# Will this change to a Trainium2 kernel pass its check?

The kernel runs 3 model parts in a row (swinl, fnetl, tinyllama) on the 8 cores of one Trainium2 chip. It is written with Tile and Bass and kept as a source tree under src/, which a build step joins into one file. The check builds it, runs it in the instruction-level simulator with the race detector on, and compares the outputs with a reference. The source before the change passes.

## The change

~~~diff
--- a/src/common/arena.py
+++ b/src/common/arena.py
@@ -8,7 +8,7 @@
     "w_mlp2": 16384,
     "w_l3": 69632,
     "out": 9216,
-    "x2": 23392,
+    "x2": 27488,
 }
 class Arena:
     def __init__(self, nc):
--- a/src/schedule.py
+++ b/src/schedule.py
@@ -94,6 +94,7 @@
     ln_mid.transposed(k)
     ln_mid.send(k, "c")
     ln_mid.to_channels(k)
+    k.rank_act = nc.scalar.partition_id()
     warm(k, 14, 7, hot(k, "w_v"))
     ln_mid.send(k, "d", k.at["h2cg"])
     k.stream.pieces(2, k.at["h2cg"], k.at["x1_1"], *(k.at[f"mix_got{m}_sent"] for m in range(3)))
@@ -145,36 +146,37 @@
     warm(k, 2, 7, hot(k))
     tokens.add(k, "red2_2", 2, 6)
     tokens.second(k, (2,), (6,), (lambda: warm(k, 2, 7, hot(k)), lambda: mlp.critical_rows(k, 2)))
+    k.pool.wait(*(k.at[f"partd{i}"] for i in range(3)))
     tokens.send_transposed(k, "z", t["y1o"][:, 2, :], 2, k.at["y1o2"], 7, k.dve)
     k.stream.until("w_dn3_3", k.at["z_sent"])
-    for i in range(3):
-        mlp.send(k, "d", i)
     ln_mid.send(k, "e")
     inputs.squares(k)
     fnetl_mlp.up(k, 0, 2, (2, 3))
     inputs.transposed(k)
     inputs.scale(k, 6)
+    for i in range(3):
+        mlp.reduce(k, i, k.at["z"])
 def last_part(k):
     down.second_half(k)
     tokens.send_rows(k, 2)
-    k.rank, k.rank_act = k.nc.sync.partition_id(), k.nc.scalar.partition_id()
+    k.rank = k.nc.sync.partition_id()
 def tinyllama(k):
     gate_up.matmuls(k, range(4))
     fnetl_mlp.down(k, 0, 0, 6, (k.act, k.act))
     fnetl_mlp.send(k, 0)
-    mlp.finish(k, "d", 2, ((32, 64), (64, 80)), k.at["y0c0"], k.at["y0c1"])
-    mlp.send_rows(k, k.at["y0c1"], k.at["y0d1"])
     down.pad(k)
     gate_up.matmuls(k, range(4, 8))
     fnetl_mlp.down(k, 1, 0, 6, (k.act, k.act))
     fnetl_mlp.send(k, 1)
+    mlp.finish_d(k, k.at["y0c0"], k.at["y0c1"])
+    mlp.send_rows(k, k.at["y0c1"], k.at["y0d"])
     mlp.up(k, "e", (2, 3, 6))
     gate_up.matmuls(k, range(8, 12))
     gate_up.matmuls(k, range(12, 16), (0,))
     gate_up.silu(k, 0)
     for i in range(2):
         mlp.down(k, "e", i, (2, 6)[i], (k.dve, k.act))
-        mlp.send(k, "e", i)
+        mlp.send(k, i)
     gate_up.matmuls(k, range(12, 16), (1,))
     gate_up.silu(k, 1)
     gate_up.transpose(k, 0, 1)
@@ -185,9 +187,9 @@
     for a in range(2):
         tokens.add(k, f"red2_{a}", a, 2 + a)
     tokens.second(k, (0, 1), (2, 3), (lambda: last_part(k), lambda: down.sums(k)))
-    mlp.finish(k, "e", 0, ((0, 32),))
+    mlp.finish_e(k, 0)
     for a in range(2):
         tokens.send_rows(k, a)
-    mlp.send_last_rows(k, k.at["y0e1"])
+    mlp.send_last_rows(k, k.at["y0e_rows"])
     down.finish(k)
 
--- a/src/swinl/ln_mid.py
+++ b/src/swinl/ln_mid.py
@@ -55,6 +55,9 @@
         k.act.wait(k.pe.mark(nc.tensor.matmul(out, lhsT=t["ones"][:], rhs=t["b_dn1"][:, 384 * n : 384 * n + 384], start=False, stop=True, skip_group_check=True)))
         dst = t["x1c"][64:128, :].rearrange("p (s j b) -> p j s b", s=8, b=16)[:, 3 * n : 3 * n + 3]
         k.at[f"x1c{n}"] = copy(k, k.act, dst, out[64:128, :].rearrange("p (j s b) -> p j s b", s=8, b=16))
-        k.give([k.at[f"x1c{n}"]], n)
     k.exchange.send("x1o", t["x1o"][:], t["x1c"][80:128, :], k.at["x1c0"], k.at["x1c1"], rearrange="R (a b) (S c) -> S (R b) a c", sizes={"a": 3, "S": 8})
+    for n in range(2):
+        k.act.wait(k.at["xn2_0"], k.at["xn2_1"])
+        k.at["x1b"] = copy(k, k.act, t["x1"][:, 384 * n : 384 * n + 384], k.arena.bank(n)[:, :384])
+        k.give([k.at["x1b"]], n)
 
--- a/src/swinl/mlp.py
+++ b/src/swinl/mlp.py
@@ -58,25 +58,28 @@
         if j % 2:
             dst, src = (t[name][:, j - 1 : j + 1, :].rearrange("p k r -> p (k r)") for name in ("redc", "partc"))
             k.exchange.send(f"redc{j // 2}", dst, src, done[-2:], rearrange="R (S b) f -> S (R b) f")
-def send(k, batch, i, *after):
-    dst, src = (k.t[name + batch][:, i, :] for name in ("red", "part"))
-    k.exchange.send(f"red{batch}{i}", dst, src, k.at[f"part{batch}{i}"], *after, rearrange="R (S b) f -> S (R b) f")
-def finish(k, batch, b0, rows, *after):
+def reduce(k, i, *after):
+    g = BATCHES["d"][0] + i
+    k.exchange.send(f"redd{i}", k.t["reds"][16 * g : 16 * g + 16, :], k.t["partd"][:, i, :], *after, reduce="R (S b) f -> S b f", op=OP.add)
+def finish_d(k, *after):
+    k.dve.wait(k.at["x1b"], *(k.at[f"redd{i}_sent"] for i in range(3)), *after)
+    for rows in (slice(32, 64), slice(64, 80)):
+        k.at["y0d"] = k.dve.mark(k.nc.vector.tensor_tensor(out=k.t["y0"][rows, :], in0=k.t["reds"][rows, :], in1=k.t["x1"][rows, :], op=OP.add))
+def send(k, i):
+    dst, src = (k.t[name][:, i, :] for name in ("rede", "parte"))
+    k.exchange.send(f"rede{i}", dst, src, k.at[f"parte{i}"], rearrange="R (S b) f -> S (R b) f")
+def finish_e(k, b0):
     nc, t = k.nc, k.t
-    lo, hi = BATCHES[batch]
     k.take(b0, b0 + 1)
     for n in range(2):
         c, out = slice(384 * n, 384 * n + 384), k.arena.bank(b0 + n)[:, :384]
-        nc.tensor.matmul(out, lhsT=t["ones"][:], rhs=t["b_dn1"][:, c], start=True, stop=False)
-        for g in range(lo, hi):
-            k.pe.wait(k.at[f"red{batch}{g - lo}"])
+        for g in range(2):
+            k.pe.wait(k.at[f"rede{g}"])
             at = 128 - 16 * g
-            inst = nc.tensor.matmul(out, lhsT=t["wsel"][:, at : at + 128], rhs=t["red" + batch][:, g - lo, c], start=False, stop=g == hi - 1)
-        k.dve.wait(k.pe.mark(inst), k.at["x1s1"], *after)
-        for r0, r1 in rows:
-            done = k.dve.mark(nc.vector.tensor_tensor(out=t["y0"][r0:r1, c], in0=out[r0:r1, :], in1=t["x1"][r0:r1, c], op=OP.add))
-        k.give([done], b0 + n)
-        k.at[f"y0{batch}{n}"] = done
+            inst = nc.tensor.matmul(out, lhsT=t["wsel"][:, at : at + 128], rhs=t["rede"][:, g, c], start=g == 0, stop=g == 1)
+        k.dve.wait(k.pe.mark(inst), k.at["x1b"])
+        k.at["y0e_rows"] = k.dve.mark(nc.vector.tensor_tensor(out=t["y0"][:32, c], in0=out[:32, :], in1=t["x1"][:32, c], op=OP.add))
+        k.give([k.at["y0e_rows"]], b0 + n)
 def critical_rows(k, b0):
     nc, t = k.nc, k.t
     k.take(b0, b0 + 1)
--- a/src/swinl/plan.py
+++ b/src/swinl/plan.py
@@ -46,7 +46,7 @@
     ("h2dg", "w_in", 0, [128, 8, 6, 48], BF16),
     ("hidd", "w_in", 4608, [128, 3, 3, 128], BF16),
     ("partd", "w_in", 6912, [128, 3, 768], BF16),
-    ("redd", "w_in", 11520, [128, 3, 768], BF16),
+    ("reds", "w_in", 11520, [128, 768], BF16),
     ("rede", "w_in", 16128, [128, 2, 768], BF16),
     ("h2eg", "w_in", 0, [128, 8, 6, 32], BF16),
     ("hide", "x2", 21856, [128, 3, 2, 128], BF16),
--- a/src/tinyllama/down.py
+++ b/src/tinyllama/down.py
@@ -20,7 +20,7 @@
     for n in range(4):
         m = k.pe.mark(part(k, n, range(3, HID_TILES)))
         lane, c = (k.dve, k.act)[n % 2], slice(512 * n, 512 * n + 512)
-        lane.wait(m, *(k.at[f"redd{i}_sent"] for i in range(3)))
+        lane.wait(m)
         bank = k.arena.bank(BANKS[n])
         done = copy(k, lane, t["part3"][:, c], bank)
         k.give([done], BANKS[n])
--- a/src/tinyllama/plan.py
+++ b/src/tinyllama/plan.py
@@ -13,7 +13,7 @@
     ("th", "w_dft", 4096, [128, 704], F32),
     ("hid3", "w_dft", 6912, [128, 704], BF16),
     ("hidT3", "w_in", 4608, [128, 6, 128], BF16),
-    ("part3", "w_in", 6912, [128, 2048], BF16),
+    ("part3", "x2", 23392, [128, 2048], BF16),
     ("y2", "w_in", 21248, [128, 512], BF16),
     ("gated", "w_dft", 8704, [128, 704], F32),
     ("red3", "x2", 17760, [96, 2048], BF16),
~~~

## Review

The change replaces mlp.send for batch d with mlp.reduce, which calls k.exchange.send with the arguments reduce and op. Starting from that hunk of src/swinl/mlp.py, what do the surrounding lines show about who writes partd and y0, and which marks do they set?

~~~text
$ cat -n src/swinl/mlp.py | sed -n '1,80p'
1	from src.common.gather import to_rank0
2	from src.common.lanes import copy
3	from src.common.types import ACT, OP
4	from src.swinl.config import BATCHES, HIDDEN_TILES
5	from src.swinl.ln_in import col
6	def up(k, batch, banks):
7	    nc, t = k.nc, k.t
8	    lo, hi = BATCHES[batch]
9	    blocks, arrivals = hi - lo, k.at[f"h2{batch}g"]
10	    w = t["w_up1"][:].rearrange("p k (c m) -> p k m c", m=HIDDEN_TILES)
11	    k.pe.wait(k.at["w_up1"])
12	    step = 6 // len(arrivals)
13	    outs, last = [], {}
14	    for i, arrived in enumerate(arrivals):
15	        for m in range(HIDDEN_TILES):
16	            if i == 0:
17	                k.take(banks[m])
18	                outs.append(k.arena.bank(banks[m])[:, : 128 * blocks])
19	            k.pe.wait(arrived)
20	            for kt in range(step * i, step * i + step):
21	                last[m] = nc.tensor.matmul(outs[m], lhsT=w[:, kt, m, :], rhs=t[f"h2{batch}g"][:, :, kt, :], start=kt == 0, stop=kt == 5)
22	            if i == len(arrivals) - 1:
23	                gelu(k, batch, m, outs[m], k.pe.mark(last[m]), banks[m])
24	def gelu(k, batch, m, out, ready, bank):
25	    blocks = BATCHES[batch][1] - BATCHES[batch][0]
26	    k.act.wait(ready)
27	    dst = k.t["hid" + batch][:, m].rearrange("p a (r b) -> p r a b", b=16)
28	    src = out.rearrange("p (r a b) -> p r a b", a=blocks, b=16)
29	    k.at[f"hid{batch}{m}"] = k.act.mark(k.nc.scalar.activation(dst, src, ACT.Gelu_apprx_tanh, bias=col(k, "b_up", m)))
30	    k.give([k.at[f"hid{batch}{m}"]], bank)
31	def down(k, batch, i, b0, lanes):
32	    nc, t = k.nc, k.t
33	    k.pe.wait(k.at["w_dn1"], *(k.at[f"hid{batch}{m}"] for m in range(HIDDEN_TILES)))
34	    k.take(b0, b0 + 1)
35	    done = []
36	    for n, lane in enumerate(lanes):
37	        out = k.arena.bank(b0 + n)[:, :384]
38	        for m in range(HIDDEN_TILES):
39	            inst = nc.tensor.matmul(out, lhsT=t["hid" + batch][:, m, i, :], rhs=t["w_dn1"][:, m, 384 * n : 384 * n + 384], start=m == 0, stop=m == 2)
40	        lane.wait(k.pe.mark(inst))
41	        done.append(copy(k, lane, t["part" + batch][:, i, 384 * n : 384 * n + 384], out))
42	        k.give([done[n]], b0 + n)
43	    k.at[f"part{batch}{i}"] = done
44	def down_channels(k, banks):
45	    nc, t = k.nc, k.t
46	    k.pe.wait(k.at["w_dn1"], *(k.at[f"hidc{m}"] for m in range(HIDDEN_TILES)))
47	    done = []
48	    for j in range(6):
49	        b = banks[j % len(banks)]
50	        k.take(b)
51	        out = k.arena.bank(b)[:, :384]
52	        for m in range(HIDDEN_TILES):
53	            inst = nc.tensor.matmul(out, lhsT=t["w_dn1"][:, m, 128 * j : 128 * j + 128], rhs=t["hidc"][:, m].rearrange("p a r -> p (a r)"), start=m == 0, stop=m == 2)
54	        lane = (k.dve, k.act)[j % 2]
55	        lane.wait(k.pe.mark(inst))
56	        done.append(copy(k, lane, t["partc"][:, j, :], out))
57	        k.give(done[-1:], b)
58	        if j % 2:
59	            dst, src = (t[name][:, j - 1 : j + 1, :].rearrange("p k r -> p (k r)") for name in ("redc", "partc"))
60	            k.exchange.send(f"redc{j // 2}", dst, src, done[-2:], rearrange="R (S b) f -> S (R b) f")
61	def send(k, batch, i, *after):
62	    dst, src = (k.t[name + batch][:, i, :] for name in ("red", "part"))
63	    k.exchange.send(f"red{batch}{i}", dst, src, k.at[f"part{batch}{i}"], *after, rearrange="R (S b) f -> S (R b) f")
64	def finish(k, batch, b0, rows, *after):
65	    nc, t = k.nc, k.t
66	    lo, hi = BATCHES[batch]
67	    k.take(b0, b0 + 1)
68	    for n in range(2):
69	        c, out = slice(384 * n, 384 * n + 384), k.arena.bank(b0 + n)[:, :384]
70	        nc.tensor.matmul(out, lhsT=t["ones"][:], rhs=t["b_dn1"][:, c], start=True, stop=False)
71	        for g in range(lo, hi):
72	            k.pe.wait(k.at[f"red{batch}{g - lo}"])
73	            at = 128 - 16 * g
74	            inst = nc.tensor.matmul(out, lhsT=t["wsel"][:, at : at + 128], rhs=t["red" + batch][:, g - lo, c], start=False, stop=g == hi - 1)
75	        k.dve.wait(k.pe.mark(inst), k.at["x1s1"], *after)
76	        for r0, r1 in rows:
77	            done = k.dve.mark(nc.vector.tensor_tensor(out=t["y0"][r0:r1, c], in0=out[r0:r1, :], in1=t["x1"][r0:r1, c], op=OP.add))
78	        k.give([done], b0 + n)
79	        k.at[f"y0{batch}{n}"] = done
80	def critical_rows(k, b0):
~~~

Which file across src/common defines send for the exchange?

~~~text
$ grep -rnE 'def |sem|reduce|_sent' src/common
src/common/norm.py:2:def stats(k, st, chunks, *after):
src/common/norm.py:7:def finish(k, st, mv, eps, m):
src/common/norm.py:13:def rsqrt(k, out, x, *after):
src/common/norm.py:17:def shift(k, mv, *after):
src/common/warm.py:1:def warm(k, n, bank, data, width=512):
src/common/arena.py:14:    def __init__(self, nc):
src/common/arena.py:24:    def put(self, name, zone, offset, shape, dtype):
src/common/arena.py:32:    def aliases(self, name):
src/common/arena.py:35:    def bank(self, b, n=1, dtype=F32):
src/common/stream.py:5:    def __init__(self, k):
src/common/stream.py:7:        self.ring = [k.tc.alloc_semaphore(f"load_{i}") for i in range(RING + HEAD)]
src/common/stream.py:8:    def add(self, loads):
src/common/stream.py:18:    def until(self, last, *after):
src/common/stream.py:22:    def pieces(self, n, *after):
src/common/stream.py:26:    def issue(self):
src/common/stream.py:39:    def __init__(self, k, lane, name):
src/common/stream.py:41:    def load(self, parts, *after):
src/common/stream.py:42:        sem = self.k.tc.alloc_semaphore(f"{self.name}_{self.n}")
src/common/stream.py:46:            self.lane.e.dma_start(out=dst, in_=src).then_inc(sem, 16)
src/common/stream.py:47:        return sem, 16 * len(parts)
src/common/lanes.py:2:    def __init__(self, tc, engine, name):
src/common/lanes.py:3:        self.e, self.sem, self.n, self.seen = engine, tc.alloc_semaphore(f"{name}_lane"), 0, {}
src/common/lanes.py:4:    def mark(self, inst):
src/common/lanes.py:5:        inst.then_inc(self.sem, 1)
src/common/lanes.py:7:        return self.sem, self.n
src/common/lanes.py:8:    def wait(self, *marks):
src/common/lanes.py:13:            sem, n = m
src/common/lanes.py:14:            if self.seen.get(sem.num, 0) < n:
src/common/lanes.py:15:                self.e.wait_ge(sem, n)
src/common/lanes.py:16:                self.seen[sem.num] = n
src/common/lanes.py:17:    def then(self, inst):
src/common/lanes.py:21:def copy(k, lane, dst, src):
src/common/consts.py:17:def diagonal(k, out, step, base, value=1.0):
src/common/consts.py:19:def first(k):
src/common/consts.py:26:def reversal(k):
src/common/consts.py:31:def windows(k):
src/common/consts.py:40:def one_hot(k, bank):
src/common/consts.py:51:def mean8(k, bank):
src/common/consts.py:58:def small(k, eps):
src/common/exchange.py:2:    def __init__(self, k):
(63 lines in all)
~~~

The mlp.py lines show partd written by down through copies and old finish reading redd, wsel and b_dn1; they do not show the reads of y0 after line 80. The grep pointed to src/common/exchange.py line 2. How does send treat reduce and op, which queue carries it, and which semaphores does it raise?

~~~text
$ cat -n src/common/exchange.py | sed -n '1,60p'
1	class Exchange:
2	    def __init__(self, k):
3	        self.k, self.n = k, 0
4	    def send(self, name, dst, src, *after, **form):
5	        k, tc = self.k, self.k.tc
6	        got, sent = tc.alloc_semaphore(f"got_{self.n}", fresh=True), tc.alloc_semaphore(f"sent_{self.n}")
7	        self.n += 1
8	        k.pool.wait(*after)
9	        i = k.nc.gpsimd.remote_dma_broadcast_einops(dst, src, remote_sem=got, local_sem=sent, **form)
10	        k.at[name] = got, i.ins.remote_sem_inc()
11	        k.at[name + "_sent"] = sent, k.nc.gpsimd.remote_dma_broadcast_local_sem_inc
12	        k.sent.append(k.at[name + "_sent"])
~~~

exchange.py lines 9 to 11 show that send passes reduce and op unchanged to remote_dma_broadcast_einops, with got as remote semaphore and sent as local one, while the new finish_d waits on the sent marks. What does the library say on reduce and local semaphores in that call?

~~~text
$ grep -rnE 'remote_dma_broadcast|remote_sem_inc|remote_dma.*reduce' lib/concourse
(library or docs, not printed)
~~~

The grep pointed to bass_interp.py line 2211 and mesh.py line 244, which name the reduce form, to a call at mesh.py line 350 and to tile.py line 647, but did not show which semaphore marks the data of a reduce. What does docs/ say about the reduce form: who reads, who writes, and which semaphore means that the result has landed?

~~~text
$ grep -rnE 'reduce=|`reduce`|local_sem\b.*(reduc|land|read)|def remote_dma_broadcast_einops' docs
(nothing)
~~~

The earlier grep pointed to lib/concourse/bass_interp.py line 2211, whose sentence speaks of the reduce form, and it left open who reads and who writes. What do the lines around it show about the sources, the destination and the semaphores of that form?

~~~text
$ cat -n lib/concourse/bass_interp.py | sed -n '2195,2270p'
(library or docs, not printed)
~~~

bass_interp.py lines 2210 to 2212 speak of instructions that reduce, as floats, a buffer of every one of their chip's eight cores into a single one; a search in docs/ found nothing on it. The diff puts reds in zone w_in and moves part3 into zone x2: which tiles lie in both zones, with which offsets and shapes?

~~~text
$ grep -rnE '"(w_in|x2)", [0-9]+|"(w_in|x2)":|BATCHES =|"(x1|y0|x1c|wsel)",' src
src/swinl/config.py:4:BATCHES = {"c": (5, 8), "d": (2, 5), "e": (0, 2)}
src/swinl/plan.py:4:    ("w_q", "w_in", 0, [128, 6, 384], BF16),
src/swinl/plan.py:5:    ("w_k", "w_in", 4608, [128, 6, 384], BF16),
src/swinl/plan.py:6:    ("w_v", "w_in", 9216, [128, 6, 384], BF16),
src/swinl/plan.py:7:    ("vtab", "w_in", 13824, [128, 3, 480], BF16),
src/swinl/plan.py:22:    ("xw", "w_in", 16704, [128, 2, 768], BF16),
src/swinl/plan.py:23:    ("p", "w_in", 19776, [128, 2, 4, 256], BF16),
src/swinl/plan.py:36:    ("x1", "x2", 0, [128, 768], F32),
src/swinl/plan.py:37:    ("xn2", "x2", 3072, [128, 768], BF16),
src/swinl/plan.py:38:    ("y0", "x2", 4608, [128, 768], BF16),
src/swinl/plan.py:39:    ("h2c", "x2", 6144, [128, 6, 48], BF16),
src/swinl/plan.py:40:    ("h2d", "x2", 6720, [128, 6, 48], BF16),
src/swinl/plan.py:41:    ("h2e", "x2", 7296, [128, 6, 32], BF16),
src/swinl/plan.py:46:    ("h2dg", "w_in", 0, [128, 8, 6, 48], BF16),
src/swinl/plan.py:47:    ("hidd", "w_in", 4608, [128, 3, 3, 128], BF16),
src/swinl/plan.py:48:    ("partd", "w_in", 6912, [128, 3, 768], BF16),
src/swinl/plan.py:49:    ("redd", "w_in", 11520, [128, 3, 768], BF16),
src/swinl/plan.py:50:    ("rede", "w_in", 16128, [128, 2, 768], BF16),
src/swinl/plan.py:51:    ("h2eg", "w_in", 0, [128, 8, 6, 32], BF16),
src/swinl/plan.py:52:    ("hide", "x2", 21856, [128, 3, 2, 128], BF16),
src/swinl/plan.py:54:    ("x1c", "w_o", 0, [128, 768], BF16),
src/common/arena.py:4:    "w_in": 24576,
src/common/arena.py:11:    "x2": 23392,
src/common/consts.py:4:    ("wsel", "const", 256, [128, 256], BF16),
src/common/consts.py:13:    ("mod16", "x2", 16896, [16, 128], BF16),
src/common/consts.py:14:    ("mod12", "x2", 17152, [12, 96], BF16),
src/common/consts.py:15:    ("blk8", "x2", 17408, [8, 128], BF16),
src/tinyllama/plan.py:15:    ("hidT3", "w_in", 4608, [128, 6, 128], BF16),
src/tinyllama/plan.py:16:    ("part3", "w_in", 6912, [128, 2048], BF16),
src/tinyllama/plan.py:17:    ("y2", "w_in", 21248, [128, 512], BF16),
src/tinyllama/plan.py:19:    ("red3", "x2", 17760, [96, 2048], BF16),
src/tinyllama/plan.py:20:    *((f"y2g{n}", "x2", 7680 + 1024 * n, [128, 512], BF16) for n in range(4)),
src/fnetl/plan.py:6:    ("rows2", "x2", 14848, [8, 5, 128], BF16),
src/fnetl/plan.py:9:    ("gains", "x2", 13824, [128, 4, 128], BF16),
src/fnetl/plan.py:15:    ("xrow", "x2", 7680, [16, 3, 8, 128], BF16),
src/fnetl/plan.py:23:    ("x1f", "w_in", 19200, [128, 3, 128], F32),
~~~

The bass_interp.py lines did not show which semaphore marks the folded data. The library grep pointed to lib/concourse/tile.py line 647, on the local increment of a broadcast or another form. What do lines 625 to 690 say on the meaning of the two semaphores under reduce?

~~~text
$ cat -n lib/concourse/tile.py | sed -n '625,690p'
(library or docs, not printed)
~~~

tile.py lines 648 to 651 say, of a reduce broadcast in a collective that is given local_sem, that its local slot alone tells when the write is done, so waiting on the sent marks likely suits reds. Open hazards: nobody in the diff waits for got of redd; x1 is overwritten; peers read partd; x2 grows. Where do sent lists, fresh semaphores, x1, xn2 and z occur?

~~~text
$ grep -rnE '\.sent\b|self\.tc\b.*=|fresh|t\["x1"\]|xn2_|xn2\{|x1s1|f"xn2|"z"|rank_act|"red3"|x1_[01{]' src
src/swinl/ln_mid.py:10:        k.dve.wait(k.at[f"x1_{n}"])
src/swinl/ln_mid.py:13:        k.at[f"x1s{n}"] = k.act.mark(nc.scalar.copy(t["x1"][:, 384 * n : 384 * n + 384], y))
src/swinl/ln_mid.py:17:    k.act.wait(m, k.at["x1s1"])
src/swinl/ln_mid.py:18:    k.at["xn2_1"] = k.act.mark(nc.scalar.activation(t["xn2"][:, 384:], t["x1"][:, 384:], ACT.Identity, bias=t["mv2"][:, 2:3], scale=t["mv2"][:, 1:2]))
src/swinl/ln_mid.py:20:    k.at["xn2_0"] = k.dve.mark(nc.vector.tensor_scalar(out=t["xn2"][:, :384], in0=t["x1"][:, :384], scalar1=t["mv2"][:, 0:1], scalar2=t["mv2"][:, 1:2], op0=OP.subtract, op1=OP.mult))
src/swinl/ln_mid.py:25:    k.pe.wait(k.at["xn2_0"], k.at["xn2_1"])
src/swinl/mlp.py:75:        k.dve.wait(k.pe.mark(inst), k.at["x1s1"], *after)
src/swinl/mlp.py:77:            done = k.dve.mark(nc.vector.tensor_tensor(out=t["y0"][r0:r1, c], in0=out[r0:r1, :], in1=t["x1"][r0:r1, c], op=OP.add))
src/swinl/oproj.py:20:            k.at[f"x1_{n}"] = k.pe.mark(inst)
src/schedule.py:99:    k.stream.pieces(2, k.at["h2cg"], k.at["x1_1"], *(k.at[f"mix_got{m}_sent"] for m in range(3)))
src/schedule.py:148:    tokens.send_transposed(k, "z", t["y1o"][:, 2, :], 2, k.at["y1o2"], 7, k.dve)
src/schedule.py:160:    k.rank, k.rank_act = k.nc.sync.partition_id(), k.nc.scalar.partition_id()
src/common/exchange.py:6:        got, sent = tc.alloc_semaphore(f"got_{self.n}", fresh=True), tc.alloc_semaphore(f"sent_{self.n}")
src/common/exchange.py:12:        k.sent.append(k.at[name + "_sent"])
src/common/gather.py:8:    got, sent = k.tc.alloc_semaphore(f"{name}_got", fresh=True), k.tc.alloc_semaphore(f"{name}_sent")
src/common/gather.py:25:    k.sent.append((sent, 16 * n))
src/common/kernel.py:7:        self.tc, self.nc, self.ins = tc, tc.nc, ins
src/common/kernel.py:12:        self.t, self.dram, self.at, self.sent = {}, {}, {}, []
src/common/kernel.py:29:        for sem, n in self.sent:
src/tinyllama/down.py:27:        k.exchange.send(f"red3_{n}", t["red3"][:, c], t["part3"][32:, c], done, rearrange="R (S b) f -> S (R b) f")
src/tinyllama/down.py:38:        m = k.pe.mark(nc.tensor.matmul(y[rows, :], lhsT=t["wsel12"][:], rhs=t["red3"][:, 512 * n : 512 * n + 512], start=True, stop=True, skip_group_check=True))
src/tinyllama/inputs.py:15:    k.dve.wait(k.at["z"], k.at["g_col"], k.at["yf_mm0_1"], k.at["yf_mm1_1"])
src/tinyllama/plan.py:19:    ("red3", "x2", 17760, [96, 2048], BF16),
src/stores.py:15:        queue, rank = ((k.nc.sync, k.rank), (k.nc.scalar, k.rank_act))[n % 2]
~~~

inputs.py line 15 waits on z and ln_mid.py lines 13 to 20 show x1 written and read before xn2; those lines did not show what the exchange sends for z. kernel.py line 29 loops over self.sent. What happens at the kernel's end with the sent marks and fresh semaphores, given that the got marks of redd lose their waiter?

~~~text
$ cat -n src/common/kernel.py | sed -n '1,45p'
1	from src.common.arena import Arena
2	from src.common.exchange import Exchange
3	from src.common.lanes import Lane
4	from src.common.stream import Side, Stream
5	class Kernel:
6	    def __init__(self, tc, ins):
7	        self.tc, self.nc, self.ins = tc, tc.nc, ins
8	        nc = tc.nc
9	        self.pe, self.act, self.dve = Lane(tc, nc.tensor, "pe"), Lane(tc, nc.scalar, "act"), Lane(tc, nc.vector, "dve")
10	        self.pool, self.sp = Lane(tc, nc.gpsimd, "pool"), Lane(tc, nc.sync, "sp")
11	        self.arena = Arena(nc)
12	        self.t, self.dram, self.at, self.sent = {}, {}, {}, []
13	        self.bank_free = {b: () for b in range(8)}
14	        self.stream, self.exchange = Stream(self), Exchange(self)
15	        self.act_side, self.pool_side, self.sp_side = Side(self, self.act, "aside"), Side(self, self.pool, "pside"), Side(self, self.sp, "sside")
16	    def put(self, plan):
17	        for name, zone, offset, shape, dtype in plan:
18	            self.t[name] = self.arena.put(name, zone, offset, shape, dtype)
19	    def put_dram(self, plan):
20	        for name, shape, dtype in plan:
21	            self.dram[name] = self.nc.dram_tensor(name, list(shape), dtype)
22	    def take(self, *banks):
23	        for b in banks:
24	            self.pe.wait(*self.bank_free[b])
25	    def give(self, marks, *banks):
26	        for b in banks:
27	            self.bank_free[b] = tuple(marks)
28	    def close(self, done, early):
29	        for sem, n in self.sent:
30	            self.pool.wait((sem, n))
31	        self.pool.mark(self.nc.gpsimd.memset(self.t["tiny"][:, 2:3], 0.0))
32	        early = dict(early)
33	        for name in list(early):
34	            for other in self.arena.aliases(name) if name in self.t else ():
35	                early.setdefault(other, early[name])
36	        rest = [self.arena.psum[:]] + [t[:] for n, t in self.t.items() if n not in early]
37	        for lane in (self.pe, self.act, self.dve, self.pool):
38	            done[lane.sem, lane.n] = list(rest)
39	        for name, marks in early.items():
40	            for sem, n in marks:
41	                done.setdefault((sem, n), []).append(self.t[name][:] if name in self.t else self.dram[name][:, :])
~~~

kernel.py lines 28 to 30 make Pool wait for each sent mark at the end, and show no wait there for got marks, so the got semaphores of redd appear unwaited. What do the library sources say about fresh semaphores and about the remote semaphore of a reduce, in case such unwaited increments count as a race?

~~~text
$ grep -rnE 'fresh: bool|``fresh|fresh=True|remote_sem.*reduc|reduc.*remote_sem|peers?.* (has|have) (been )?read|reads_done|(unwaited|never waited|nobody waits|no wait).*sem' lib/concourse
(library or docs, not printed)
~~~

The library grep did not state what a reduce's remote semaphore means; mesh.py line 367 adds reads_done to another count, so it likely counts peer reads. It pointed to lib/concourse/tile_rust.pyi line 734 for fresh. Do its lines say whether an unwaited fresh semaphore may be cleared or reused while increments arrive?

~~~text
$ cat -n lib/concourse/tile_rust.pyi | sed -n '715,775p'
(library or docs, not printed)
~~~

tile_rust.pyi lines 735 to 747 say that a semaphore from alloc_semaphore is cleared and freed at the close of the context, unless a free_semaphores call within a critical section does so before, and that fresh=True never takes an id that was cleared during the open context; they do not say how a late increment is judged. Does the check report the unwaited got semaphores of redd, or does the changed kernel pass?

## Verdict

1. The change makes batch d a reduce: each core folds its peers' partd into reds. bass_interp.py 2210-2212 (float reduces) and tile.py 648-651 (a collective's sends) describe this form.
2. Write of reds: tile.py 648-651 says, of a collective's reduce broadcast with local_sem, that the local slot marks it. finish_d waits on the sent marks, so this is likely closed.
3. Peers' reads of partd: Pool waits for partd before z is sent, and the reduce waits for z. The send of z inside tokens was not read, so this is likely covered but open.
4. Overwrite of partd: part3 leaves w_in 6912. In x2 it lies from 23392, where hide ends (21856 + 3*2*128*2 = 23392), to 23392 + 2048*2 = 27488. No listed later tile overlaps partd. The total SBUF size was not read and stays open.
5. x1: act overwrites it after xn2_0 and xn2_1, the last listed readers of its old value in the changed source (ln_mid.py 18, 20). The bias matmul before it was seen only in the hunk.
6. Semaphores: exchange.py 6-10 allocates got as the remote semaphore. Old finish waited for redd got (mlp.py 72). finish_d waits for sent, and close makes Pool wait for the sent list (kernel.py 29-30). By tile_rust.pyi 735-737 the semaphores from alloc_semaphore are cleared and freed at the close of the context, unless a free_semaphores call within a critical section does so before. Peers likely raise got after their reads (mesh.py 350, 367), and no line read orders those increments with the clear.
7. Step 6 weighs most: likely a semaphore race. How the detector treats it was not read.

Forecast: semaphore race.

## The check

~~~text
tile_stack_swinl_fnetl_tinyllama.py: 37 modules, 1551 lines
E   concourse.bass_interp.WorkerRaceCondition: Worker process crashed during simulation: 1 (exit code 1), 2 (exit code 1), 3 (exit code 1), 4 (exit code 1), 6 (exit code 1), 7 (exit code 1), 8 (exit code 1)
E   Worker 1 raised bass_rust.SemaphoreRace: Pool (I-4086) clears semaphore 175:got_22 from 64 to 0 but is not ordered after these increments of it, which may then land after it:
E     core 0 (I-1646) (incremented it to 8)
E     core 6 (I-1646) (incremented it to 16)
E     core 5 (I-1646) (incremented it to 24)
E     core 3 (I-1646) (incremented it to 32)
E     core 2 (I-1646) (incremented it to 40)
E     core 7 (I-1646) (incremented it to 48)
E     core 1 (I-1646) (incremented it to 56)
E     core 4 (I-1646) (incremented it to 64)
E   (The other workers' errors are in this exception's `raised`, and on stderr.)
1 failed
~~~

## Finding the cause

The run ended in a semaphore race on got_22, cleared by Pool from 64 with eight core increments of 8 each that nothing orders before it. Which other got semaphores do the workers' messages in check.log name?

~~~text
$ grep -rnE 'SemaphoreRace|clears semaphore' check.log
30:bass_rust.SemaphoreRace: Pool (I-4086) clears semaphore 175:got_22 from 64 to 0 but is not ordered after these increments of it, which may then land after it:
52:bass_rust.SemaphoreRace: Pool (I-4086) clears semaphore 175:got_22 from 64 to 0 but is not ordered after these increments of it, which may then land after it:
74:bass_rust.SemaphoreRace: Pool (I-4086) clears semaphore 175:got_22 from 64 to 0 but is not ordered after these increments of it, which may then land after it:
96:bass_rust.SemaphoreRace: Pool (I-4086) clears semaphore 175:got_22 from 64 to 0 but is not ordered after these increments of it, which may then land after it:
118:bass_rust.SemaphoreRace: Pool (I-4086) clears semaphore 175:got_22 from 64 to 0 but is not ordered after these increments of it, which may then land after it:
140:bass_rust.SemaphoreRace: Pool (I-4086) clears semaphore 175:got_22 from 64 to 0 but is not ordered after these increments of it, which may then land after it:
162:bass_rust.SemaphoreRace: Pool (I-4086) clears semaphore 175:got_22 from 64 to 0 but is not ordered after these increments of it, which may then land after it:
185:E   Worker 1 raised bass_rust.SemaphoreRace: Pool (I-4086) clears semaphore 175:got_22 from 64 to 0 but is not ordered after these increments of it, which may then land after it:
~~~

The output names a got semaphore that reaches 64, and exchange.py line 10 takes its count from remote_sem_inc. Where is remote_sem_inc defined in lib/concourse?

~~~text
$ grep -rnE 'def remote_sem_inc|def remote_dma_broadcast_einops|remote_dma_broadcast_local_sem_inc *[:=]' lib/concourse
(library or docs, not printed)
~~~

The got semaphores are numbered by the order of exchange sends, as exchange.py lines 6 and 7 show. Where in src/ are sends made through the exchange, through mlp.send, mlp.reduce, ln_mid.send or send_transposed, so that got_22 can be tied to a name?

~~~text
$ grep -rnE 'exchange\.send\(|mlp\.(send|reduce)|ln_mid\.send|send_transposed\(|send_rows\(|\.close\(|def reduce' src
src/swinl/mix.py:13:    k.exchange.send(f"mix_got{m}", t["mix_got"][:, m], t["mix"][:, m], k.at[f"mix{m}"], rearrange="R (S b) i c -> S (R b) i c")
src/swinl/ln_mid.py:48:        k.exchange.send(f"h2{batch}g{i}", out, src[:, lo:hi, :].rearrange("p k c -> p (k c)"), ready, *after, repeat="R p c -> S p R c")
src/swinl/ln_mid.py:58:    k.exchange.send("x1o", t["x1o"][:], t["x1c"][80:128, :], k.at["x1c0"], k.at["x1c1"], rearrange="R (a b) (S c) -> S (R b) a c", sizes={"a": 3, "S": 8})
src/swinl/mlp.py:60:            k.exchange.send(f"redc{j // 2}", dst, src, done[-2:], rearrange="R (S b) f -> S (R b) f")
src/swinl/mlp.py:61:def reduce(k, i, *after):
src/swinl/mlp.py:63:    k.exchange.send(f"redd{i}", k.t["reds"][16 * g : 16 * g + 16, :], k.t["partd"][:, i, :], *after, reduce="R (S b) f -> S b f", op=OP.add)
src/swinl/mlp.py:70:    k.exchange.send(f"rede{i}", dst, src, k.at[f"parte{i}"], rearrange="R (S b) f -> S (R b) f")
src/swinl/mlp.py:96:def send_rows(k, *after):
src/swinl/mlp.py:101:    k.exchange.send("y0e", k.t["y0ge"][:], k.t["y0"][:32, :], *after, repeat="R (g b) c -> S (R b) g c", sizes={"g": 2})
src/schedule.py:30:        k.close(done, stores.arrivals(k))
src/schedule.py:74:    k.exchange.send("x_got", k.t["x_got"][:], k.t["x_own"][:], k.at["x_own"], rearrange="R (S b) f -> S (R b) f")
src/schedule.py:95:    ln_mid.send(k, "c")
src/schedule.py:99:    ln_mid.send(k, "d", k.at["h2cg"])
src/schedule.py:115:    fourier.send_rows(k)
src/schedule.py:128:    tokens.send_transposed(k, "xT2", t["x1hi"][:, 2, :], 2, k.at["x1hi2"], 7, k.dve)
src/schedule.py:137:    fnetl_mlp.send(k, 2)
src/schedule.py:139:        tokens.send_transposed(k, f"xT{a}", t["x1hi"][:, a, :], a, k.at[f"x1hi{a}"], (7, 6)[a], k.dve)
src/schedule.py:150:    tokens.send_transposed(k, "z", t["y1o"][:, 2, :], 2, k.at["y1o2"], 7, k.dve)
src/schedule.py:152:    ln_mid.send(k, "e")
src/schedule.py:158:        mlp.reduce(k, i, k.at["z"])
src/schedule.py:161:    tokens.send_rows(k, 2)
src/schedule.py:166:    fnetl_mlp.send(k, 0)
src/schedule.py:170:    fnetl_mlp.send(k, 1)
src/schedule.py:172:    mlp.send_rows(k, k.at["y0c1"], k.at["y0d"])
src/schedule.py:179:        mlp.send(k, i)
src/schedule.py:192:        tokens.send_rows(k, a)
src/schedule.py:193:    mlp.send_last_rows(k, k.at["y0e_rows"])
src/tinyllama/down.py:27:        k.exchange.send(f"red3_{n}", t["red3"][:, c], t["part3"][32:, c], done, rearrange="R (S b) f -> S (R b) f")
src/tinyllama/down.py:41:        k.exchange.send(f"y2g_{n}", t[f"y2g{n}"][32:, :], t["y2"][32 * n : 32 * n + 12, :], done, repeat="R b f -> S (R b) f")
src/tinyllama/inputs.py:38:    k.exchange.send("rms", t["rms"][:], own[:16, :], m, repeat="R b f -> S (R b) f")
src/fnetl/tokens.py:70:def send_transposed(k, name, src, a, ready, bank, lane):
src/fnetl/tokens.py:79:    k.exchange.send(name, t["xT"][:, a], t["xTo"][:, a, :], done, repeat="R p f -> S p R f")
src/fnetl/tokens.py:80:def send_rows(k, a, *after):
src/fnetl/tokens.py:82:    k.exchange.send(f"y1g{a}", dst, k.t["y1o"][:, a, :], k.at[f"y1o{a}"], *after, repeat="R (h b) c -> S (R b) h c", sizes={"h": 8})
src/fnetl/mlp.py:39:    k.exchange.send(f"red2_{a}", t["red2"][:, a, :], t["part2"][:, a, :], k.at[f"part2_{a}"], *after, rearrange="R (S b) f -> S (R b) f")
src/fnetl/fourier.py:34:def send_rows(k):
src/fnetl/fourier.py:35:    k.exchange.send("xrow", k.t["xrow"][:], k.t["xs"][:], k.at["xs"], rearrange="R (S b) a c -> S b a R c")
src/fnetl/fourier.py:65:    k.exchange.send(f"yf{a}", t["red2"][:, a, :], t["part2"][:, a, :], k.at[f"yf_part{a}"], *after, rearrange="R (S b) f -> S (R b) f")
~~~

check.log names got_22 alone, at the same clear, in every worker message found, so the log gives no second name. The library grep pointed to lib/concourse/bass.py line 811 for the broadcast call. Do its lines and those around it say what the remote semaphore of a reduce counts?

~~~text
$ cat -n lib/concourse/bass.py | sed -n '805,856p'
(library or docs, not printed)
~~~

The grep for remote_sem_inc pointed to lib/concourse/mybir.pyi lines 1175 and 1192, in two instruction classes. What do the lines around them say on the count of the broadcast instruction, and does reduce alter it?

~~~text
$ cat -n lib/concourse/mybir.pyi | sed -n '1150,1195p'
(library or docs, not printed)
~~~

The grep over src/ showed which calls send, and schedule.py line 30 calls close. Which sends stand before mlp.reduce in schedule.py from line 66 to 145, so that the number 22 of got_22 can be counted?

~~~text
$ cat -n src/schedule.py | sed -n '66,145p'
66	    k.rank_pool = nc.gpsimd.partition_id()
67	def second_loads(k):
68	    k.stream.until("sin_t")
69	    swinl_loads.block(k, k.rank_pool, k.at["s2"])
70	    fnetl_loads.channels(k, "cos_d", k.pool_side, k.rank_pool)
71	def swinl(k):
72	    nc = k.nc
73	    attention.run(k, lambda: second_loads(k))
74	    k.exchange.send("x_got", k.t["x_got"][:], k.t["x_own"][:], k.at["x_own"], rearrange="R (S b) f -> S (R b) f")
75	    nc.scalar.preload_act_table(ACT.Gelu_apprx_tanh)
76	    fnetl_loads.channels(k, "sin_d", k.pool_side, k.rank_pool)
77	    k.stream.pieces(3, k.at["mix_got2_sent"], k.at["x_got_sent"])
78	    consts.one_hot(k, 7)
79	    tables.spread(k, 2)
80	    consts.mean8(k, 3)
81	    inputs.gain(k, 7)
82	    oproj.begin(k)
83	    warm(k, 10, 6, hot(k, "w_v"))
84	    mix.transpose(k, 0, 4)
85	    ln_in.more_columns(k)
86	    mix.transpose(k, 1, 5)
87	    oproj.add(k, 0)
88	    mix.transpose(k, 2, 3)
89	    oproj.add(k, 1)
90	    oproj.residual(k)
91	    oproj.add(k, 2)
92	    warm(k, 4, 7, hot(k, "w_v"))
93	    ln_mid.normalize(k)
94	    ln_mid.transposed(k)
95	    ln_mid.send(k, "c")
96	    ln_mid.to_channels(k)
97	    k.rank_act = nc.scalar.partition_id()
98	    warm(k, 14, 7, hot(k, "w_v"))
99	    ln_mid.send(k, "d", k.at["h2cg"])
100	    k.stream.pieces(2, k.at["h2cg"], k.at["x1_1"], *(k.at[f"mix_got{m}_sent"] for m in range(3)))
101	    k.pe.wait(k.at["w_up1"])
102	    warm(k, 8, 7, hot(k))
103	    mlp.up(k, "c", (4, 5, 6))
104	    mlp.down_channels(k, (0, 1, 7))
105	    fourier.begin(k)
106	    mlp.up(k, "d", (4, 5, 6))
107	    tables.transpose(k, (0, 1, 7))
108	    warm(k, 2, 0, hot(k))
109	def fnetl(k):
110	    t, both = k.t, (k.dve, k.act)
111	    k.stream.pieces(1, k.at["redc2"])
112	    for i in range(3):
113	        fourier.add(k, i)
114	    warm(k, 2, 0, hot(k))
115	    fourier.send_rows(k)
116	    fourier.positions(k, 2, 1, 7, k.dve)
117	    warm(k, 2, 0, hot(k))
118	    fourier.channels(k, 2, 0, both)
119	    fourier.send(k, 2)
120	    fourier.positions(k, 0, 2, 2, k.dve)
121	    for a in range(2):
122	        fourier.channels(k, a, (4, 0)[a], both)
123	        fourier.send(k, a)
124	    tokens.begin_first(k, 2, 6)
125	    tokens.add(k, "yf2", 2, 6)
126	    tokens.first(k, (2,), (6,), (lambda: tokens.begin_first(k, 0, 2), lambda: tokens.begin_first(k, 1, 3)))
127	    k.stream.pieces(3, k.at["yf2"])
128	    tokens.send_transposed(k, "xT2", t["x1hi"][:, 2, :], 2, k.at["x1hi2"], 7, k.dve)
129	    tokens.low_part(k, 2)
130	    for a in range(2):
131	        warm(k, 2, 7, hot(k))
132	        tokens.add(k, f"yf{a}", a, 2 + a)
133	    warm(k, 1, 7, hot(k))
134	    k.stream.pieces(4, k.at["xT2"])
135	    tokens.first(k, (0, 1), (2, 3), (lambda: fnetl_mlp.up(k, 2, 3, (4, 5, 0, 1)), tokens.nothing))
136	    fnetl_mlp.down(k, 2, 2, 4, both)
137	    fnetl_mlp.send(k, 2)
138	    for a in range(2):
139	        tokens.send_transposed(k, f"xT{a}", t["x1hi"][:, a, :], a, k.at[f"x1hi{a}"], (7, 6)[a], k.dve)
140	    for a in range(2):
141	        tokens.low_part(k, a)
142	    k.stream.pieces(2, k.at["red2_2"])
143	    tokens.begin_second(k, 2, 6)
144	    for i in range(3):
145	        mlp.down(k, "d", i, (0, 4)[i % 2], (k.act, k.act))
~~~

bass.py lines 811 to 846 give no meaning for the count, and mybir.pyi line 1167 names CCE_REMOTE_SEM_INCS_PER_PEER without a value. schedule.py lines 66 to 145 order the sends made there, but not how many pieces ln_mid.send makes. How many does it make per batch, to place got_22?

~~~text
$ cat -n src/swinl/ln_mid.py | sed -n '22,63p'
22	    nc, t = k.nc, k.t
23	    banks = []
24	    xn = t["xn2"][:].rearrange("p (c k) -> p k c", k=6)
25	    k.pe.wait(k.at["xn2_0"], k.at["xn2_1"])
26	    for half in range(2):
27	        b = 2 + half
28	        k.take(b)
29	        pt = k.arena.bank(b, dtype=BF16).rearrange("p (k c) -> p k c", c=128)
30	        for j in range(3):
31	            kt = 3 * half + j
32	            inst = nc.tensor.transpose(pt[:, j, :], xn[:, kt, :], t["ident"][:])
33	        (k.dve, k.act)[half].wait(k.pe.mark(inst), k.at["cols"])
34	        banks.append(pt)
35	    for batch, (lo, hi) in BATCHES.items():
36	        for j in range(3):
37	            src, dst = [b[:, j, 16 * lo : 16 * hi] for b in banks], t["h2" + batch]
38	            a = k.dve.mark(nc.vector.tensor_scalar(out=dst[:, j, :], in0=src[0], scalar1=col(k, "g_m", j), scalar2=col(k, "b_m", j), op0=OP.mult, op1=OP.add))
39	            b = k.act.mark(nc.scalar.activation(dst[:, 3 + j, :], src[1], ACT.Identity, bias=col(k, "b_m", 3 + j), scale=col(k, "g_m", 3 + j)))
40	        k.at["h2" + batch] = [a, b]
41	    k.give([a], 2)
42	    k.give([b], 3)
43	def send(k, batch, *after):
44	    src, dst, marks = k.t["h2" + batch], k.t[f"h2{batch}g"], k.at["h2" + batch]
45	    parts = ((0, 3, marks[:1]), (3, 6, marks[1:])) if batch == "c" else ((0, 6, marks),)
46	    for i, (lo, hi, ready) in enumerate(parts):
47	        out = dst[:, :, lo:hi, :].rearrange("p r k c -> p r (k c)")
48	        k.exchange.send(f"h2{batch}g{i}", out, src[:, lo:hi, :].rearrange("p k c -> p (k c)"), ready, *after, repeat="R p c -> S p R c")
49	    k.at[f"h2{batch}g"] = [k.at[f"h2{batch}g{i}"] for i in range(len(parts))]
50	def to_channels(k):
51	    nc, t = k.nc, k.t
52	    for n in range(2):
53	        k.pe.wait(k.at[f"x1s{n}"], k.at["colb"])
54	        out = k.arena.bank(n)[:, :384]
55	        k.act.wait(k.pe.mark(nc.tensor.matmul(out, lhsT=t["ones"][:], rhs=t["b_dn1"][:, 384 * n : 384 * n + 384], start=False, stop=True, skip_group_check=True)))
56	        dst = t["x1c"][64:128, :].rearrange("p (s j b) -> p j s b", s=8, b=16)[:, 3 * n : 3 * n + 3]
57	        k.at[f"x1c{n}"] = copy(k, k.act, dst, out[64:128, :].rearrange("p (j s b) -> p j s b", s=8, b=16))
58	    k.exchange.send("x1o", t["x1o"][:], t["x1c"][80:128, :], k.at["x1c0"], k.at["x1c1"], rearrange="R (a b) (S c) -> S (R b) a c", sizes={"a": 3, "S": 8})
59	    for n in range(2):
60	        k.act.wait(k.at["xn2_0"], k.at["xn2_1"])
61	        k.at["x1b"] = copy(k, k.act, t["x1"][:, 384 * n : 384 * n + 384], k.arena.bank(n)[:, :384])
62	        k.give([k.at["x1b"]], n)
~~~

The library grep pointed to lib/concourse/bass_core_rust.pyi line 284 for the broadcast call in its native form. Do lines 284 to 303 say what remote_sem counts under reduce?

~~~text
$ cat -n lib/concourse/bass_core_rust.pyi | sed -n '280,320p'
(library or docs, not printed)
~~~

schedule.py lines 150 to 158 hold z, batch e of ln_mid.send, inputs.squares, inputs.transposed and inputs.scale ahead of the reductions, and inputs.py line 38 sends rms. In which function of inputs.py does that send stand, before or after the reductions are issued?

~~~text
$ grep -rnE '^def |exchange\.send' src/tinyllama/inputs.py
5:def gain(k, bank):
13:def transposed(k):
21:def squares(k):
24:def scale(k, bank):
38:    k.exchange.send("rms", t["rms"][:], own[:16, :], m, repeat="R b f -> S (R b) f")
~~~

The lines of ln_mid.py give two sends for batch c and one each for d and e, and rms is sent in inputs.scale, ahead of the reductions; the native stub says nothing of the remote count. The sends before mlp.reduce take numbers 0 to 21, so got_22 is redd0. Does a wait for the three got marks at close cure the race?

Pool clears got_22 at 64 while nothing orders the eight increments of 8 before it. Ahead of mlp.reduce stand 3 mix_got, x_got, 2 h2cg, x1o, h2dg, 3 redc, xrow, 3 yf, xT2, red2_2, xT0, xT1, z, h2eg and rms, 22 sends in all, so got_22 belongs to redd0. Before the change, finish made PE wait for k.at of redd0 to redd2, their got marks. The new finish_d waits for the sent marks instead, and kernel.py lines 29 and 30 make Pool wait at the end for what the sent list holds, to which exchange.py line 12 adds local marks. The got marks of redd thus have no waiter. Peers' increments, likely raised once they have read partd, may land after the clear.

~~~diff
--- a/src/swinl/mlp.py
+++ b/src/swinl/mlp.py
@@ -61,6 +61,7 @@
 def reduce(k, i, *after):
     g = BATCHES["d"][0] + i
     k.exchange.send(f"redd{i}", k.t["reds"][16 * g : 16 * g + 16, :], k.t["partd"][:, i, :], *after, reduce="R (S b) f -> S b f", op=OP.add)
+    k.sent.append(k.at[f"redd{i}"])
 def finish_d(k, *after):
     k.dve.wait(k.at["x1b"], *(k.at[f"redd{i}_sent"] for i in range(3)), *after)
     for rows in (slice(32, 64), slice(64, 80)):
~~~

Pool waits at close for the got marks of redd0, redd1 and redd2 before the semaphores are cleared, so the semaphore race should be gone. The reductions and finish_d keep their timing. The check likely passes, provided that remote_sem_inc gives 64 for a reduce.

~~~text
tile_stack_swinl_fnetl_tinyllama.py: 37 modules, 1552 lines
Relative error of output 0 in the simulator: 4.323e-03
Relative error of output 1 in the simulator: 5.455e-03
Relative error of output 2 in the simulator: 6.889e-03
1 passed
~~~

## Why

In src/swinl/mlp.py the change turned the sends of batch d into reductions, and finish_d makes DVE wait for the sent marks of redd0 to redd2, where the old finish made PE wait for their got marks. exchange.py line 12 adds only the sent marks to k.sent, the list for which close in kernel.py makes Pool wait. The run stopped with a SemaphoreRace: Pool cleared got_22, by the order of sends redd0's, from 64, not ordered after increments by eight cores. Appending the got marks to k.sent in mlp.reduce made the check pass; the runs do not isolate redd1 and redd2. Here the kernel passed with a wait on redd's got marks, by PE in finish or by Pool at close, and failed on got_22 where only redd's sent marks were waited for.

Read before the verdict: src/swinl/mlp.py:1-80, src/common/exchange.py:1-60, lib/concourse/bass_interp.py:2195-2270, lib/concourse/tile.py:625-690, src/common/kernel.py:1-45, lib/concourse/tile_rust.pyi:715-775.
